# Will this change to a Trainium2 kernel pass its check?

The kernel runs 3 model parts in a row (falcon, hunyuan, whisper) on the 8 cores of one Trainium2 chip. It is written with Tile and Bass and kept as a source tree under src/, which a build step joins into one file. The check builds it, runs it in the instruction-level simulator with the race detector on, and compares the outputs with a reference. The source before the change passes.

## The change

~~~diff
--- a/src/common/memory_map.py
+++ b/src/common/memory_map.py
@@ -49,8 +49,8 @@
     "gate": (0, 5.5, "h_co", "h_norm"), "w_down": (5.5, 16.5, "h_norm", "h_down"), "hid": (22, 9, "h_up", "h_down"),
     "part": (31, 8.25, "h_down", "h_down"), "u3": (31, 4.5, "h_up", "h_up"), "xb": (35.5, 2.0625, "h_up", "h_up"),
     "t4": (39.25, 5.5, "h_down", "h_down"), 
-    "recv": (48, 11, "h_up", "w_self"), "recv4": (202, 2.75, "h_up", "w_self"), "recv5": (44.75, 2.75, "h_up", "w_self"), "o": (172, 2.0625, "h_up", "w_self"), "gated": (174.0625, 1.375, "h_up", "w_self"),
-    "gsl": (175.4375, 0.6875, "h_norm", "w_self"),
+    "recv": (48, 11, "h_up", "w_self"), "recv4": (202, 2.75, "h_up", "w_self"), "recv5": (44.75, 2.75, "h_up", "w_self"), "o": (172, 2.0625, "h_up", "w_self"),
+    "gsl": (175.4375, 0.6875, "h_norm", "w_self"), "t4_late": (189, 5.5, "w_self", "w_self"),
 }
 WHISPER = {
     "x": (162.75, 2.75, "h_up", "w_self"), "rows": (165.5, 4, "h_up", "w_mlp"),
--- a/src/hunyuan/layer.py
+++ b/src/hunyuan/layer.py
@@ -157,10 +157,11 @@
 def down(L):
     D, F, guest = down_matmul, down_finish, L.fill.emit
     run_steps(
-        (D, L, 0), (D, L, 1), (F, L, 0, True), (D, L, 2), (guest,), (D, L, 3), (guest, 2), (D, L, 4), (guest, 2), (D, L, 5),
+        (D, L, 0), (D, L, 1), (D, L, 2), (F, L, 0, True), (guest,), (D, L, 3), (guest, 2), (D, L, 4), (guest, 2), (D, L, 5),
         (F, L, 1), (guest,), (F, L, 2), (guest, 3),
     )
-def finish_rest(L):
-    for tt in range(3, NT):
-        down_finish(L, tt, on_pe=True)
+def finish_rest(L, *tts):
+    L.t4 = Ring(L, "t4", [128, 4, SL], F32, 2, "t4_late")
+    for tt in tts:
+        down_finish(L, tt)
 
--- a/src/hunyuan/mlp.py
+++ b/src/hunyuan/mlp.py
@@ -43,7 +43,6 @@
     L.u3 = Ring(L, "u3", [128, 8, HALF], F32, 3)
     L.t4 = Ring(L, "t4", [128, 4, SL], F32, 2)
     L.o = L.sb("o", [128, NT, SL], BF16, "o")
-    L.gated = L.sb("gated", [128, 2, SL], F32, "gated")
 @scoped
 def prepare_up(L, k0, k1):
     nc = L.nc
@@ -95,8 +94,8 @@
     scatter(L, L.recv[tt][:], part[:].rearrange("p (s n) -> p s n", n=SL), alone=tt == NT - 1)
 @scoped
 def down_finish(L, tt, on_pe=False):
-    bank, scratch = (L.bank("sum", [128, SL], F32)[:], L.gated) if on_pe else (None, L.t4.next())
-    finish_sums(L, L.o[:, tt, :], L.recv[tt], L.x2tok[:, tt, :], L.gsl[:], bank, scratch[:])
+    bank = L.bank("sum", [128, SL], F32)[:] if on_pe else None
+    finish_sums(L, L.o[:, tt, :], L.recv[tt], L.x2tok[:, tt, :], L.gsl[:], bank, L.t4.next()[:])
     if tt == 0:
         L.x_next.send(L.o[:, tt, :])
         L.nc.sync.dma_start(out=L.out[0:128, :], in_=L.x_next.all_rows())
--- a/src/whisper/layer.py
+++ b/src/whisper/layer.py
@@ -50,11 +50,12 @@
     L.exchange.reserve([host.out_rows.buffer()])
     L.exchange.open(receive_buffers(L, Shelf(L, "rec")), 10)
     self_attention(L)
-    finish_rest(host)
+    finish_rest(host, 3, 4)
     late_fills(L)
     L.kv = CrossKV(L)
     L.fill.emit(PLAN["e1"])
     self_output(L)
+    finish_rest(host, 5)
     collect_rows(host)
     L.fill.emit(PLAN["e2"])
 def cross_attend(L, host):
~~~

## Review

The diff moves the adds of token tiles 3 to 5 onto a new tile pair t4_late at offset 189 with lifetime w_self, and removes the tile gated. What does src/common/memory_map.py place around 189 to 194.5, and what do the lifetime names mean there?

~~~text
$ cat -n src/common/memory_map.py | sed -n '1,80p'
1	from src.common.types import KB
2	SBUF_BYTES = 207 * KB + 512
3	PHASES = (
4	    "f_ln", "f_att0", "f_att1", "f_up0", "f_down0", "f_up1", "f_down1", "f_tail", "f_end",
5	    "h_qkv", "h_att", "h_out", "h_cq", "h_co", "h_norm", "h_up", "h_down",
6	    "w_self", "w_cross", "w_mlp",
7	)
8	class Region:
9	    def __init__(self, lo, size, first, last):
10	        self.lo, self.size, self.used = int(lo), int(size), 0
11	        self.first, self.last = PHASES.index(first), PHASES.index(last)
12	def regions_of(layer, table):
13	    return {f"{layer}.{name}": Region(lo * KB, size * KB, first, last) for name, (lo, size, first, last) in table.items()}
14	FALCON = {
15	    "w_q": (0, 8, "f_ln", "f_att1"), "w_k": (8, 8, "f_ln", "f_att1"), "w_v": (16, 8, "f_ln", "f_att1"),
16	    "qk": (24, 8, "f_ln", "f_att1"), "v": (32, 4.5, "f_ln", "f_att1"), "alibi": (36.5, 16, "f_ln", "f_att1"),
17	    "w_o": (52.5, 64, "f_ln", "f_att1"),
18	    "early": (116.5, 32, "f_ln", "f_ln"),
19	    "neg": (148.5, 12, "f_ln", "f_att1"), "weights": (160.5, 6, "f_ln", "f_att1"), "wT": (166.5, 6, "f_ln", "f_att1"),
20	    "hag01": (172.5, 16, "f_ln", "f_att0"), "hag2": (188.5, 8, "f_ln", "f_att1"),
21	    "ln": (196.5, 2, "f_ln", "f_ln"), "keep": (198.5, 7.5, "f_ln", "f_end"),
22	    "x2_0": (116.5, 4, "f_att1", "f_down0"), "x2_1": (120.5, 4, "f_att1", "f_end"),
23	    "xn2": (124.5, 2, "f_att1", "f_up0"), "send2": (126.5, 4, "f_att0", "f_up0"),
24	    "b_down": (130.5, 2, "f_att1", "f_up0"), "b_o": (196.5, 2, "f_att0", "f_up0"),
25	    "w_up0": (132.5, 16, "f_att0", "f_up1"), "w_up1": (0, 16, "f_up0", "f_up1"), "w_down": (16, 32, "f_up0", "f_tail"),
26	    "h2_0": (172.5, 16, "f_att1", "f_up0"), "h2_1": (52.5, 16, "f_up0", "f_up1"),
27	    "hid_0": (188.5, 8, "f_up0", "f_down0"), "hid_1": (68.5, 8, "f_up1", "f_tail"),
28	    "stage": (76.5, 16, "f_down0", "f_end"), "parts": (94.5, 16, "f_down0", "f_end"),
29	    "rows": (148.5, 2, "f_down0", "f_end"), "sum4": (168.5, 8, "f_down0", "f_tail"),
30	}
31	HUNYUAN = {
32	    "x_lo": (176.5, 11, "f_down0", "h_qkv"), "x_hi": (52.5, 5.5, "f_down1", "h_qkv"), "x_own": (124.5, 2.75, "f_down0", "h_out"),
33	    "w_q": (48, 3.78125, "f_down1", "h_qkv"), "w_k": (11, 3.78125, "f_down1", "h_qkv"), "w_v": (188.5, 3.78125, "f_down1", "h_qkv"),
34	    "w_mod01": (127.25, 11, "f_down1", "f_down1"), "w_mod2": (140.75, 5.5, "f_down1", "h_qkv"),
35	    "b_qkv": (118.625, 1.03125, "f_down1", "h_qkv"), "late": (146.25, 1, "f_down1", "h_out"), "keep": (194, 4.5, "f_down1", "h_down"), "heads": (110.5, 8.09375, "f_down1", "h_att"),
36	    "xh": (0, 11, "f_down1", "h_qkv"), "hT": (16, 16.5, "f_end", "h_qkv"),
37	    "zn": (36, 2.75, "f_end", "h_out"), "z": (43.5, 4.125, "f_end", "h_out"), "text": (127.25, 13.5, "f_tail", "h_out"),
38	    "pt": (176.5, 13.5, "h_att", "h_att"), "mix": (190, 2.0625, "h_att", "h_att"),
39	    "Kall": (94.25, 8, "h_qkv", "h_co"), "Vall": (102.25, 5.5625, "h_qkv", "h_co"), "mixg": (78.5, 5.5, "h_qkv", "h_out"),
40	    "w_o0123": (150.5, 22, "f_end", "h_out"), "w_o4": (59, 5.5, "f_end", "h_out"), "w_o5": (38.75, 2.75, "f_end", "h_out"),
41	    "w_cq": (0, 30.25, "h_att", "h_cq"), "w_co01": (48, 11, "h_att", "h_co"), "w_co23": (64.5, 11, "h_att", "h_co"),
42	    "w_co4": (59, 5.5, "h_cq", "h_co"), "w_co5": (75.5, 2.75, "h_cq", "h_co"),
43	    "keep2": (198.5, 3.5, "h_qkv", "h_down"),
44	    "mixT": (30.5, 2.0625, "h_out", "h_out"), "u": (33, 3, "h_out", "h_out"),
45	    "xpT": (113.3125, 4.125, "h_out", "h_up"), "x1T": (117.4375, 4.125, "h_out", "h_co"), "x1b": (121.5625, 2.0625, "h_out", "h_cq"),
46	    "cross": (30.5, 17.4375, "h_cq", "h_norm"), "w_mod345": (127.25, 16.5, "h_cq", "h_co"), "w_up": (146.25, 16.5, "h_cq", "h_up"),
47	    "qc": (78.5, 3, "h_cq", "h_co"), "cT": (81.5, 2.0625, "h_cq", "h_norm"), "x2rows": (83.5625, 2.75, "h_cq", "h_up"),
48	    "rall": (86.3125, 3, "h_cq", "h_up"), "x2tok": (89.3125, 2.0625, "h_cq", "w_self"), "cAll": (176.5, 16.5, "h_cq", "h_up"),
49	    "gate": (0, 5.5, "h_co", "h_norm"), "w_down": (5.5, 16.5, "h_norm", "h_down"), "hid": (22, 9, "h_up", "h_down"),
50	    "part": (31, 8.25, "h_down", "h_down"), "u3": (31, 4.5, "h_up", "h_up"), "xb": (35.5, 2.0625, "h_up", "h_up"),
51	    "t4": (39.25, 5.5, "h_down", "h_down"), 
52	    "recv": (48, 11, "h_up", "w_self"), "recv4": (202, 2.75, "h_up", "w_self"), "recv5": (44.75, 2.75, "h_up", "w_self"), "o": (172, 2.0625, "h_up", "w_self"), "gated": (174.0625, 1.375, "h_up", "w_self"),
53	    "gsl": (175.4375, 0.6875, "h_norm", "w_self"),
54	}
55	WHISPER = {
56	    "x": (162.75, 2.75, "h_up", "w_self"), "rows": (165.5, 4, "h_up", "w_mlp"),
57	    "w_k": (91.5, 6.25, "h_up", "w_self"), "w_v": (97.75, 6.25, "h_up", "w_self"), "w_q": (104, 6.25, "h_up", "w_self"),
58	    "gb_a": (110.25, 2.5, "h_up", "w_self"), "gb_cm": (142.5, 2.5, "h_up", "w_self"), "w_o": (138.75, 3.75, "h_up", "w_self"),
59	    "w_ck": (117.5, 6.25, "h_up", "w_cross"), "mem": (123.75, 15, "h_up", "w_cross"),
60	    "w_cq": (146.25, 6.25, "h_down", "w_cross"), "w_cv": (152.5, 6.25, "h_down", "w_cross"), "w_co": (158.75, 3.75, "h_down", "w_cross"),
61	    "w_up": (176.5, 12.5, "h_down", "w_mlp"), "w_down": (48, 12.5, "w_cross", "w_mlp"),
62	    "memT": (0, 15, "w_self", "w_cross"), "Vaug": (15, 7.5, "w_self", "w_cross"), "KTp": (22.5, 4.5, "w_self", "w_cross"),
63	    "act_self": (78.5, 8.25, "h_down", "w_self"),
64	    "rec": (27, 15.75, "w_self", "w_mlp"), "act": (60.5, 18, "w_self", "w_mlp"), "act2": (78.5, 3.5, "w_cross", "w_mlp"),
65	    "pT": (189, 5.75, "w_cross", "w_cross"),
66	    "const": (169.5, 2.5, "h_up", "w_mlp"), "keep": (194.75, 3, "w_self", "w_mlp"),
67	}
68	PROGRAM = {"const": (206, 1.5, "f_ln", "w_mlp")}
69	REGIONS = {
70	    **regions_of("falcon", FALCON), **regions_of("hunyuan", HUNYUAN), **regions_of("whisper", WHISPER), **regions_of("program", PROGRAM),
71	}
72	PSUM = {
73	    "falcon": {"acc": (0, 1), "s": (2, 3, 4), "pt": (5, 6), "o": (7,), "mlp": (0, 2, 1, 3), "sum": (7, 6), "warm": (7,)},
74	    "hunyuan": {
75	        "cond": (5,), "mod01": (6,), "heads": (7,), "mod2": (7,), "warm": (7,),
76	        "ln": (0, 1, 2), "qk": (3, 4), "v": (5, 6), "turn": (7,),
77	        "early_max": ((0, 1, 2), (3, 4, 5)), "late_max": ((0, 1, 2), (0, 1, 5)), "max": (0, 1), "scores": (2, 4), "row": (7,), "pv": (6,),
78	        "text": (6, 1), "text_kv": (4, 5), "late_vectors": (6,), "residual": (1, 2), "mix": (3,), "text_gain": (6,), "o": (0, 1, 2),
79	        "cq": (0, 1), "rms": (2,), "cross": (3, 4, 7, 3, 0, 1, 4, 7), "turn_p": (5,), "cross_pv": (6,), "mix2": (2,),
80	        "co": (0, 1, 7), "mod345": (3,), "mean": (3,), "gate": (5, 6, 5), "var": (4,), "bias_up": (7,),
~~~

The diff places t4_late at 189 to 194.5 KB; lines 1 to 80, from before the change, place at some of those bytes, among others, hunyuan.keep (194, last phase h_down), hunyuan.cAll (176.5 to 193, last h_up) and whisper.pT (189, w_cross); phases are indexed names. From the second diff file: how do down, finish_rest and the guest fills order these steps in src/hunyuan/layer.py?

~~~text
$ cat -n src/hunyuan/layer.py | sed -n '100,170p'
100	    residual_base(L)
101	    turn_mix(L, 0)
102	    text_gain(L)
103	    text_share(L)
104	    keep_warm(L, 2)
105	    turn_mix(L, 1)
106	    for g in range(0, KT, 4):
107	        o_group(L, g)
108	def cross(L):
109	    L.rstd = L.keep("rstd", [128, OWN])
110	    L.m345, L.part345 = L.keep("m345", [128, 8, 33]), L.keep("part345", [128, 33])
111	    L.qc = L.sb("qc", [E, H, OWN], BF16, "qc")
112	    L.cT = L.sb("cT", [128, 2, KT, HALF], BF16, "cT")
113	    L.x2rows = L.sb("x2rows", [OWN, D], BF16, "x2rows")
114	    L.rall = L.sb("rall", [128, 8, OWN], F32, "rall")
115	    L.x2tok = L.sb("x2tok", [128, NT, SL], BF16, "x2tok")
116	    L.cAll = Ring(L, "cAll", [128, 8, KT, HALF], BF16, 2).all()
117	    L.exchange.open([L.m345, *L.cAll, L.rall, L.x2tok], 6)
118	    L.x2T = L.xpT
119	    alloc_cross(L)
120	    load_co(L, behind=L.Vall[:])
121	    load_mod345_up(L)
122	    L.host.out_rows[-1].store()
123	    run_steps(
124	        (cq_group, L, 0), (add_b_co, L), (cq_group, L, 1), (cq_norm, L, 0), (cq_group, L, 2), (cq_norm, L, 1), (cross_scores, L, 0),
125	        (cq_group, L, 3), (cq_norm, L, 2), (cross_scores, L, 1), (cross_turn, L, 0), (cross_scores, L, 2),
126	        (cross_values, L, 0), (cq_norm, L, 3), (cross_turn, L, 1), (cross_scores, L, 3), (cross_values, L, 1), (cross_turn, L, 2),
127	        (keep_warm, L, 2, "mix2"), (turn_mix2, L, 0, 5), (cross_values, L, 2), (cross_turn, L, 3), (co_part, L, 0, 5),
128	        (cross_values, L, 3), (turn_mix2, L, 5, 8), (mod345, L), (co_part, L, 5, 8), (turn_mix2, L, 8, KT), (keep_warm, L, 1, "var"),
129	        (co_part, L, 8, KT),
130	    )
131	    mod_finish(L, L.m345[:, :, 2 * KT:3 * KT], L.modT[:, 3 * KT:4 * KT], L.cols("b_mod", 3 * KT, KT))
132	    split_gate(L)
133	def second_norm(L):
134	    centre(L)
135	    for g in (0, 4, 8):
136	        gate_rows(L, g)
137	    for k0, k1 in ((0, 3), (3, KT)):
138	        send(L, L.cAll[0][:, :, k0:k1, :], L.cT[:, 0, k0:k1, :], repeat="R p m t -> S p R m t")
139	    spread(L)
140	    gather(L, L.rall[:], L.rstd[:])
141	    send(L, L.cAll[1][:], L.cT[:, 1, :, :], repeat="R p m t -> S p R m t")
142	    load_down(L, behind=L.rall[:])
143	    L.nc.scalar.preload_act_table(ACT.Gelu_apprx_tanh)
144	    mod_finish(L, L.m345[:, :, 0:2 * KT], L.modT[:, KT:3 * KT], L.cols("b_mod", KT, 2 * KT))
145	    prepare_up(L, 0, KT)
146	    own_gate(L)
147	def up(L):
148	    alloc_ffn(L)
149	    up_first(L, lambda: residual_rows(L))
150	    L.recv = Ring(L, "recv", [128, 8, SL], BF16, NT - 2).all()
151	    L.recv += [L.sb("recv", [128, 8, SL], BF16, region) for region in ("recv4", "recv5")]
152	    L.out_rows = Rows(L, 128, T - 128)
153	    L.x_next.reserve()
154	    L.exchange.open(L.recv, NT)
155	    for ht in range(HT):
156	        up_second(L, ht)
157	def down(L):
158	    D, F, guest = down_matmul, down_finish, L.fill.emit
159	    run_steps(
160	        (D, L, 0), (D, L, 1), (F, L, 0, True), (D, L, 2), (guest,), (D, L, 3), (guest, 2), (D, L, 4), (guest, 2), (D, L, 5),
161	        (F, L, 1), (guest,), (F, L, 2), (guest, 3),
162	    )
163	def finish_rest(L):
164	    for tt in range(3, NT):
165	        down_finish(L, tt, on_pe=True)
~~~

The table of src/common/memory_map.py gives places but not the accesses. From the third diff file: where does src/hunyuan/mlp.py allocate the tiles part, t4 and o?

~~~text
$ cat -n src/hunyuan/mlp.py | sed -n '1,80p'
1	from src.common.arena import Ring
2	from src.common.elementwise import add, gelu, mul, repeated, split_bf16
3	from src.common.exchange import scatter
4	from src.common.matmul import accumulate, contract, turn_blocks
5	from src.common.mlp import finish_sums
6	from src.common.ordering import scoped
7	from src.common.ownership import own_columns, tokens_to_columns
8	from src.common.pipeline import Step
9	from src.common.types import ALU, AXIS, BF16, F32
10	from src.hunyuan.config import D, HALF, HT, KT, NT, OWN, SL
11	def split_gate(L):
12	    nc = L.nc
13	    L.gate = L.sb("gate", [128, D], F32, "gate")
14	    L.m5 = L.keep("m5", [128, KT, 2], BF16)
15	    split_bf16(nc.vector, L.m5[:, :, 0], L.m5[:, :, 1], L.modT[:, 3 * KT:4 * KT])
16	@scoped
17	def gate_rows(L, g):
18	    nc = L.nc
19	    n = min(4, KT - g)
20	    ps = L.bank("gate", [128, 4, 128], F32, g // 4)
21	    for i in range(n):
22	        contract(nc, ps[:, i, :], [(L.m5[:, g + i, j:j + 1].to_broadcast([128, 128]), L.ident[:]) for j in range(2)])
23	    nc.scalar.copy(L.gate[:, 128 * g:128 * (g + n)], ps[:, 0:n, :].rearrange("p a b -> p (a b)"))
24	@scoped
25	def own_gate(L):
26	    L.gsl = L.sb("gsl", [128, SL], F32, "gsl")
27	    own_columns(L, L.gsl[:], L.gate[:])
28	@scoped
29	def residual_rows(L):
30	    nc = L.nc
31	    gb = L.keep("gb5", [128, KT])
32	    mul(nc, gb[:], L.modT[:, 3 * KT:4 * KT], L.cols("b_down", 0, KT))
33	    xb = L.sb("xb", [128, KT, OWN], BF16, "xb")
34	    add(nc, xb[:], L.x2T[:], repeated(gb[:], OWN))
35	    for i, (m0, m1) in enumerate(((0, 6), (6, KT))):
36	        tp = L.bank("rows", [128, 8, 128], BF16, i)
37	        turn_blocks(L, tp[0:OWN], [xb[:, m, :] for m in range(m0, m1)])
38	        nc.scalar.copy(L.x2rows[:, 128 * m0:128 * m1], tp[0:OWN, 0:m1 - m0, :].rearrange("p a b -> p (a b)"))
39	    tokens_to_columns(L, L.x2tok[:], L.x2rows[:])
40	def alloc_ffn(L):
41	    L.hid = L.sb("hid", [128, HT, NT, 128], BF16, "hid")
42	    L.part = Ring(L, "part", [128, D], BF16, 3)
43	    L.u3 = Ring(L, "u3", [128, 8, HALF], F32, 3)
44	    L.t4 = Ring(L, "t4", [128, 4, SL], F32, 2)
45	    L.o = L.sb("o", [128, NT, SL], BF16, "o")
46	    L.gated = L.sb("gated", [128, 2, SL], F32, "gated")
47	@scoped
48	def prepare_up(L, k0, k1):
49	    nc = L.nc
50	    if k0 == 0:
51	        s3 = L.s3 = L.keep("s3", [128, KT, 2], BF16)
52	        split_bf16(nc.vector, s3[:, :, 0], s3[:, :, 1], L.modT[:, KT:2 * KT])
53	        L.bps = L.bank("bias_up", [128, HT, 2], F32)
54	        L.bup = L.keep("bup", [128, HT])
55	    for kt in range(k0, k1):
56	        accumulate(nc, [
57	            (L.bps[:, ht, :], L.wup[:, kt, 128 * ht:128 * ht + 128], L.s3[:, kt, :], ht == 0 and kt == 0, kt == KT - 1)
58	            for ht in range(HT)
59	        ])
60	        nc.vector.tensor_scalar(L.wup[:, kt, :], L.wup[:, kt, :], L.modT[:, 2 * KT + kt:2 * KT + kt + 1], None, ALU.mult)
61	    if k1 == KT:
62	        nc.vector.tensor_reduce(L.bup[:], L.bps[:], AXIS.X, ALU.add)
63	        add(nc, L.bup[:], L.bup[:], L.cols("b_up", 0, HT))
64	def up_pair(L, half, ht, k):
65	    return L.wup[:, k, 128 * ht:128 * ht + 128], L.cAll[half][:, :, k, :]
66	def up_finish(L, up, hf, ht):
67	    nc = L.nc
68	    u = L.u3.next()
69	    mul(nc, u[:], up[:], L.rall[:, :, HALF * hf:HALF * hf + HALF])
70	    dst = L.hid[:, ht, 3 * hf:3 * hf + 3, :].rearrange("p i (r j) -> p r i j", r=8)
71	    gelu(nc, dst, u[:].rearrange("p r (i j) -> p r i j", j=16), L.bup[:, ht:ht + 1])
72	@scoped
73	def up_first(L, meanwhile):
74	    ups = [L.bank("up", [128, 8, HALF], F32, ht) for ht in range(HT)]
75	    for k in range(KT):
76	        for ht in range(HT):
77	            contract(L.nc, ups[ht][:], [up_pair(L, 0, ht, k)], opens=k == 0, closes=k == KT - 1)
78	    meanwhile()
79	    for ht in range(HT):
80	        up_finish(L, ups[ht], 0, ht)
~~~

In the new down order of src/hunyuan/layer.py, F 0 follows D 2 instead of preceding it, and src/hunyuan/mlp.py allocates t4, part and o in alloc_ffn (lines 40 to 46); its lines past 80 were not shown. What do down_matmul and down_finish touch there?

~~~text
$ cat -n src/hunyuan/mlp.py | sed -n '81,118p'
81	@scoped
82	def up_second(L, ht):
83	    up = L.bank("up", [128, 8, HALF], F32, ht)
84	    contract(L.nc, up[:], [up_pair(L, 1, ht, k) for k in range(KT)])
85	    up_finish(L, up, 1, ht)
86	@scoped
87	def down_matmul(L, tt):
88	    part, steps = L.part.next(), []
89	    for i, (c0, c1) in enumerate(((0, 512), (512, 1024), (1024, D))):
90	        bank = L.bank("down", [128, 512], F32, (tt % 2 if tt < NT - 1 else 0, i))
91	        ps, pairs = bank[:, 0:c1 - c0], [(L.hid[:, ht, tt, :], L.wdn[:, ht, c0:c1]) for ht in range(HT)]
92	        empty = lambda c0=c0, c1=c1, ps=ps: L.nc.scalar.copy(part[:, c0:c1], ps)
93	        steps.append(Step(bank, ps, pairs, empty, [part] if c1 == D else []))
94	    L.pipelines.run("hunyuan_down", steps, [L.hid, *L.wdn.tiles()])
95	    scatter(L, L.recv[tt][:], part[:].rearrange("p (s n) -> p s n", n=SL), alone=tt == NT - 1)
96	@scoped
97	def down_finish(L, tt, on_pe=False):
98	    bank, scratch = (L.bank("sum", [128, SL], F32)[:], L.gated) if on_pe else (None, L.t4.next())
99	    finish_sums(L, L.o[:, tt, :], L.recv[tt], L.x2tok[:, tt, :], L.gsl[:], bank, scratch[:])
100	    if tt == 0:
101	        L.x_next.send(L.o[:, tt, :])
102	        L.nc.sync.dma_start(out=L.out[0:128, :], in_=L.x_next.all_rows())
103	def collect_rows(L):
104	    parts = L.out_rows.buffer().rearrange("(t p) (r n) -> r p t n", p=128, r=8)
105	    L.out_rows.collect(lambda r: parts[r], L.o[:, 1:, :])
~~~

The import at line 5 of src/hunyuan/mlp.py takes finish_sums from src/common/mlp.py, which down_finish calls with a bank or with none. What does finish_sums read and write with and without a bank, on which engines, and how large must the scratch tile be?

~~~text
$ cat -n src/common/mlp.py | sed -n '1,40p'
1	from src.common.elementwise import add, mul
2	from src.common.matmul import contract
3	from src.common.types import N_CORES
4	def sum_on_pe(L, bank, parts):
5	    contract(L.nc, bank, [(L.ident[:], parts[:, r, :]) for r in range(N_CORES)])
6	    return bank
7	def sum_on_dve(nc, scratch, parts):
8	    add(nc, scratch, parts[:, 0:4, :], parts[:, 4:8, :])
9	    add(nc, scratch[:, 0:2, :], scratch[:, 0:2, :], scratch[:, 2:4, :])
10	    add(nc, scratch[:, 0, :], scratch[:, 0, :], scratch[:, 1, :])
11	    return scratch[:, 0, :]
12	def finish_sums(L, out, parts, residual, gate=None, bank=None, scratch=None):
13	    nc = L.nc
14	    total = sum_on_dve(nc, scratch, parts) if bank is None else sum_on_pe(L, bank, parts)
15	    if gate is not None:
16	        mul(nc, scratch[:, 1, :], total, gate)
17	        total = scratch[:, 1, :]
18	    return add(nc, out, total, residual)
~~~

The fourth diff file calls finish_rest twice around self_output and late_fills. What surrounds these calls in src/whisper/layer.py: which tiles are allocated and which exchange is opened before finish_rest, and when does collect_rows take the output rows?

~~~text
$ cat -n src/whisper/layer.py | sed -n '1,80p'
1	from src.common.arena import Shelf
2	from src.common.types import BF16, F32, P
3	from src.common.vectors import Columns
4	from src.hunyuan.layer import finish_rest
5	from src.hunyuan.mlp import collect_rows
6	from src.whisper.config import COLS, COLUMNS, D, EPS, GH, HALF, PAD, PLAN, T
7	from src.whisper.constants import causal_masks, core_parity, early_fills, finish_masks, late_fills
8	from src.whisper.cross_attn import cross_attention, cross_maxima, cross_output, cross_queries
9	from src.whisper.cross_kv import CrossKV
10	from src.whisper.layernorm import input_moments, input_root, input_rows, input_turned, ln_gathered
11	from src.whisper.mlp import mlp
12	from src.whisper.plan import alloc_vectors, first_section, section_after_norm_c, small_sections
13	from src.whisper.self_attn import project_k, project_q, project_v, self_attention, self_output
14	def receive_buffers(L, rec):
15	    shared = []
16	    for name, n in (("recs_f", 3), ("recmA", 1), ("recmB", 2)):
17	        t = rec.tile(name, [128, 8 * n * HALF + n * PAD], BF16)
18	        L.nc.gpsimd.memset(t[:, 8 * n * HALF:], 0.0)
19	        setattr(L, name, t)
20	        shared.append(t)
21	    L.recs = L.recs_f[:, 0:24 * HALF].rearrange("p (r c) -> p r c", r=8)
22	    for name, shape, dt in (
23	        ("rec1", [T, 8, 86], F32), ("mrec", [T, GH], F32), ("orec", [128, GH, HALF], BF16),
24	        ("rec2", [T, 8, 86], F32),
25	        ("recd0", [T, 8, COLS // 2], BF16), ("recd1", [T, 8, COLS // 2], BF16), ("recf", [T, 8, COLS], BF16),
26	    ):
27	        t = rec.tile(name, shape, dt)
28	        setattr(L, name, t)
29	        shared.append(t)
30	    L.recd = (L.recd0[:], L.recd1[:])
31	    return shared
32	def load(L):
33	    L.passed, L.const = {}, Shelf(L, "const")
34	    L.cols = Columns(L.const.tile("cols", [P, sum(COLUMNS.values())], F32), COLUMNS)
35	    alloc_vectors(L)
36	    first_section(L)
37	def start(L, x, host):
38	    L.x, L.eps = x.x(D), L.eps_of[EPS]
39	    L.act = Shelf(L, "act_self")
40	    L.nc.scalar.preload_act_table_set("natural_log_exp_and_others")
41	    core_parity(L)
42	    causal_masks(L)
43	    early_fills(L)
44	    for unit in (
45	        input_moments, input_root, input_rows, input_turned, lambda L: small_sections(L, host.recv),
46	        project_k, project_v, project_q, finish_masks,
47	    ):
48	        host.fill.add(unit, L)
49	def self_attend(L, host):
50	    L.exchange.reserve([host.out_rows.buffer()])
51	    L.exchange.open(receive_buffers(L, Shelf(L, "rec")), 10)
52	    self_attention(L)
53	    finish_rest(host)
54	    late_fills(L)
55	    L.kv = CrossKV(L)
56	    L.fill.emit(PLAN["e1"])
57	    self_output(L)
58	    collect_rows(host)
59	    L.fill.emit(PLAN["e2"])
60	def cross_attend(L, host):
61	    hT = ln_gathered(L, L.rec1, L.gb_c, L.perm[:], "c")
62	    section_after_norm_c(L)
63	    host.out_rows.store()
64	    cross_queries(L, hT)
65	    diag = cross_maxima(L)
66	    cross_attention(L, diag)
67	    cross_output(L)
68	def mlp_and_store(L):
69	    mlp(L, ln_gathered(L, L.rec2, L.gb_m, L.ident[0:T, 0:T], "m"))
70	    L.exchange.close()
~~~

The diff shows that finish_rest builds Ring(L, "t4", ..., 2, "t4_late") on each of its two calls in self_attend, while Region at memory_map line 10 sets used to 0; down_finish now sums on DVE except where on_pe is true, as in F 0. Where are Ring, regions and used defined, and where are these names used?

~~~text
$ grep -rnE 'class Ring|class Shelf|\.used|REGIONS|t4\b|def sb\b|def keep\b|def next\b|finish_rest|down_finish|\.first\b|\.last\b|self_attend\b|begin_phase|def phase|PHASES' src
src/hunyuan/layer.py:15:    alloc_ffn, down_finish, down_matmul, gate_rows, own_gate, prepare_up, residual_rows, split_gate, up_first, up_second,
src/hunyuan/layer.py:158:    D, F, guest = down_matmul, down_finish, L.fill.emit
src/hunyuan/layer.py:163:def finish_rest(L):
src/hunyuan/layer.py:165:        down_finish(L, tt, on_pe=True)
src/hunyuan/mlp.py:44:    L.t4 = Ring(L, "t4", [128, 4, SL], F32, 2)
src/hunyuan/mlp.py:97:def down_finish(L, tt, on_pe=False):
src/hunyuan/mlp.py:98:    bank, scratch = (L.bank("sum", [128, SL], F32)[:], L.gated) if on_pe else (None, L.t4.next())
src/whisper/layer.py:4:from src.hunyuan.layer import finish_rest
src/whisper/layer.py:49:def self_attend(L, host):
src/whisper/layer.py:53:    finish_rest(host)
src/schedule.py:36:    whisper.self_attend(W, host=H)
src/common/show_map.py:4:from src.common.memory_map import PHASES, REGIONS, SBUF_BYTES
src/common/show_map.py:7:    at, i = 0, PHASES.index(phase)
src/common/show_map.py:8:    live = sorted((r.lo, r.lo + r.size, name) for name, r in REGIONS.items() if r.first <= i <= r.last)
src/common/show_map.py:14:            r = REGIONS[name]
src/common/show_map.py:15:            print(f"  {lo / KB:8.2f} {hi / KB:8.2f}   {name} ({PHASES[r.first]} .. {PHASES[r.last]})")
src/common/show_map.py:18:    for phase in sys.argv[1:] or PHASES:
src/common/arena.py:1:from src.common.memory_map import PHASES, REGIONS, check_map
src/common/arena.py:10:        self.enter(PHASES[0])
src/common/arena.py:12:        self.now = PHASES.index(first), PHASES.index(last or first)
src/common/arena.py:17:        r, need = REGIONS[region], bytes_of(shape, dtype)
src/common/arena.py:19:        assert r.first <= self.now[1] and self.now[0] <= r.last, f"{name}: {region} does not live in {PHASES[self.now[0]]}"
src/common/arena.py:20:        r.used = max(r.used, at + need)
src/common/arena.py:26:        slack = {name: (r.size, r.used) for name, r in REGIONS.items() if r.size - r.used >= KB}
src/common/arena.py:28:class Shelf:
src/common/arena.py:30:        self.L, self.used = L, dict.fromkeys(regions, 0)
src/common/arena.py:32:        region = next((r for r, used in self.used.items() if used + size <= self.L.size_of(r)), None)
src/common/arena.py:33:        assert region, f"no {size} bytes left in {self.used}"
src/common/arena.py:34:        at, self.used[region] = self.used[region], self.used[region] + size
src/common/arena.py:40:class Ring:
src/common/arena.py:44:    def next(self):
src/common/arena.py:52:    def next(self):
src/common/memory_map.py:3:PHASES = (
src/common/memory_map.py:10:        self.lo, self.size, self.used = int(lo), int(size), 0
src/common/memory_map.py:11:        self.first, self.last = PHASES.index(first), PHASES.index(last)
src/common/memory_map.py:51:    "t4": (39.25, 5.5, "h_down", "h_down"), 
src/common/memory_map.py:69:REGIONS = {
src/common/memory_map.py:87:    names = list(REGIONS)
src/common/memory_map.py:89:        ra = REGIONS[a]
src/common/memory_map.py:92:            rb = REGIONS[b]
(49 lines in all)
~~~

The grep shows used is a maximum at arena.py line 20, and that line 19 asserts a phase window. Two t4_late rings at one address, and the earlier keep and cAll and the later pT tiles at those bytes, are open hazards. How does src/common/arena.py create tiles and place them?

~~~text
$ cat -n src/common/arena.py | sed -n '1,75p'
1	from src.common.memory_map import PHASES, REGIONS, check_map
2	from src.common.types import KB, P, bytes_of
3	BANK_BYTES = 2048
4	class Arena:
5	    def __init__(self, tc, stack):
6	        check_map()
7	        self.sbuf = stack.enter_context(tc.sbuf_pool(name="arena", bufs=1))
8	        self.psum = stack.enter_context(tc.psum_pool(name="banks", bufs=1))
9	        self.serial = 0
10	        self.enter(PHASES[0])
11	    def enter(self, first, last=None):
12	        self.now = PHASES.index(first), PHASES.index(last or first)
13	    def unique(self, name):
14	        self.serial += 1
15	        return f"{name}_{self.serial}"
16	    def tile(self, name, shape, dtype, region, at=0):
17	        r, need = REGIONS[region], bytes_of(shape, dtype)
18	        assert at % 32 == 0 and at + need <= r.size, f"{name}: {at} + {need} bytes do not fit into {region} ({r.size})"
19	        assert r.first <= self.now[1] and self.now[0] <= r.last, f"{name}: {region} does not live in {PHASES[self.now[0]]}"
20	        r.used = max(r.used, at + need)
21	        return self.sbuf.tile(shape, dtype, name=self.unique(name), offset=r.lo + at)
22	    def bank(self, name, shape, dtype, bank):
23	        assert shape[0] <= P and BANK_BYTES * bank + bytes_of(shape, dtype) <= 8 * BANK_BYTES, (name, shape, bank)
24	        return self.psum.tile(shape, dtype, name=self.unique(name), offset=BANK_BYTES * bank)
25	    def close(self):
26	        slack = {name: (r.size, r.used) for name, r in REGIONS.items() if r.size - r.used >= KB}
27	        assert not slack, f"(bytes, used): {slack}"
28	class Shelf:
29	    def __init__(self, L, *regions):
30	        self.L, self.used = L, dict.fromkeys(regions, 0)
31	    def take(self, size):
32	        region = next((r for r, used in self.used.items() if used + size <= self.L.size_of(r)), None)
33	        assert region, f"no {size} bytes left in {self.used}"
34	        at, self.used[region] = self.used[region], self.used[region] + size
35	        return region, at
36	    def tile(self, name, shape, dtype):
37	        return self.L.sb(name, shape, dtype, *self.take(bytes_of(shape, dtype)))
38	    def ring(self, name, shape, dtype, n):
39	        return Ring(self.L, name, shape, dtype, n, *self.take(n * bytes_of(shape, dtype)))
40	class Ring:
41	    def __init__(self, L, name, shape, dtype, n, region=None, at=0):
42	        self.L, self.name, self.shape, self.dtype = L, name, shape, dtype
43	        self.n, self.region, self.at, self.turn = n, region or name, at, 0
44	    def next(self):
45	        at, self.turn = self.at + self.turn % self.n * bytes_of(self.shape, self.dtype), self.turn + 1
46	        return self.L.sb(self.name, self.shape, self.dtype, self.region, at)
47	    def all(self):
48	        return [self.next() for _ in range(self.n)]
49	class BankRing:
50	    def __init__(self, L, use, shape, dtype):
51	        self.L, self.use, self.shape, self.dtype, self.turn = L, use, shape, dtype, 0
52	    def next(self):
53	        i, self.turn = self.turn % len(self.L.banks(self.use)), self.turn + 1
54	        return self.L.bank(self.use, self.shape, self.dtype, i)
~~~

The same grep puts the call of self_attend at src/schedule.py line 36; memory_map line 35 gives hunyuan.keep the last phase h_down. Which phase is entered around that call, and what runs before and after in program order?

~~~text
$ cat -n src/schedule.py | sed -n '1,60p'
1	from src.common.handover import ColumnsHandOver, RowsHandOver
2	from src.common.program import Layer
3	from src.falcon import layer as falcon
4	from src.hunyuan import layer as hunyuan
5	from src.whisper import layer as whisper
6	def run(program):
7	    F, H, W = (Layer(program, name, out) for name, out in zip(("falcon", "hunyuan", "whisper"), program.outs))
8	    x1 = RowsHandOver(H, ("x_lo", "x_hi"), (4, 2), 1408, "x_own")
9	    x2 = ColumnsHandOver(W, "x", 96, 176)
10	    enter = program.arena.enter
11	    enter("f_ln", "f_up0")
12	    falcon.start(F, x1)
13	    falcon.first_half(F)
14	    enter("f_down0")
15	    falcon.down(F, 0)
16	    enter("f_up1")
17	    falcon.up(F, 1)
18	    enter("f_down1")
19	    hunyuan.start(H, x1, x2, host=F)
20	    falcon.down(F, 1)
21	    enter("h_qkv", "h_att")
22	    hunyuan.attention(H)
23	    enter("h_out")
24	    hunyuan.output(H)
25	    enter("h_cq", "h_co")
26	    hunyuan.cross(H)
27	    enter("h_norm")
28	    hunyuan.second_norm(H)
29	    enter("h_up")
30	    whisper.load(W)
31	    hunyuan.up(H)
32	    enter("h_down")
33	    whisper.start(W, x2, host=H)
34	    hunyuan.down(H)
35	    enter("w_self")
36	    whisper.self_attend(W, host=H)
37	    enter("w_cross")
38	    whisper.cross_attend(W, host=H)
39	    enter("w_mlp")
40	    whisper.mlp_and_store(W)
41	    program.close()
~~~

Phases at schedule.py lines 32 to 37 fit t4_late, and Ring.next takes a new tile in one of n slots by turns, and its address meets the asserts of arena lines 18 and 19; release is not shown. Open: F 0 sends after D 2, and recv 5 is read after self_output. From scatter at hunyuan/mlp.py line 3: how does src/common/exchange.py count arrivals and pick semaphores?

~~~text
$ cat -n src/common/exchange.py | sed -n '1,80p'
1	from concourse import bass
2	from concourse.libnrt import TRN2_NUM_CORES_PER_NODE, PhysicalAddress, get_dma_mask_from_physical, logical_to_physical_core_id
3	from src.common.types import CHIP, ENG, N_CORES
4	class Exchange:
5	    def __init__(self, tc):
6	        self.tc, self.nc, self.block, self.cc, self.reserved = tc, tc.nc, None, None, []
7	    def reserve(self, buffers, sends=1):
8	        self.reserved.append((buffers, sends))
9	    def open(self, buffers, sends, counted=False):
10	        self.close()
11	        for more, n in self.reserved:
12	            buffers, sends = [*buffers, *more], sends + n
13	        self.reserved.clear()
14	        shared = list({b.tensor.name: b[:] for b in buffers}.values())
15	        self.block = self.tc.collective(replica_groups=CHIP, shared_outs=shared, sems=sends + counted)
16	        self.cc = self.block.__enter__()
17	        self.count_sem = self.cc.sems[-1] if counted else None
18	        self.left, self.counted, self.sources = list(self.cc.sems[:sends]), 0, []
19	    def close(self):
20	        if self.block is not None:
21	            assert not self.left, f"{len(self.left)} sends of the block were not made"
22	            if self.sources:
23	                self.cc.wait_inc(self.count_sem, self.counted, acquire_for_writing=self.sources, block_collective=True)
24	            self.block.__exit__(None, None, None)
25	            self.block = None
26	    def take_sem(self):
27	        return self.left.pop(0)
28	class Batch:
29	    def __init__(self, L):
30	        self.exchange, self.sem, self.inc = L.exchange, L.exchange.take_sem(), 0
31	    def send(self, out, in_, counted=False, **pattern):
32	        x = self.exchange
33	        how = {"local_sem": x.count_sem} if counted else {}
34	        self.inc += x.cc.remote_dma_broadcast_einops(out, in_, remote_sem=self.sem, **how, **pattern)
35	        if counted:
36	            x.counted += x.nc.gpsimd.remote_dma_broadcast_local_sem_inc
37	            x.sources.append(in_)
38	    def wait(self, buffers, alone=False):
39	        self.exchange.cc.wait_inc(self.sem, self.inc, acquire=buffers, block_collective=alone)
40	def send(L, out, in_, alone=False, **pattern):
41	    batch = Batch(L)
42	    batch.send(out, in_, **pattern)
43	    batch.wait([out], alone)
44	def gather(L, out, in_):
45	    send(L, out, in_, repeat="R p f -> S p R f")
46	def scatter(L, out, in_, alone=False):
47	    send(L, out, in_, alone, rearrange="R p S f -> S p R f")
48	ARMS = 2 * TRN2_NUM_CORES_PER_NODE
49	def rank_of(arm):
50	    return arm.logical % N_CORES
51	def core_at(arm, rank):
52	    logical = (arm.logical - rank_of(arm) + rank) % TRN2_NUM_CORES_PER_NODE
53	    return PhysicalAddress.from_phys(logical_to_physical_core_id(logical, arm.node_id_4, trn_type="TRN2"))
54	def engines_to(source, target):
55	    return get_dma_mask_from_physical(source.phys, target.phys)
56	def to_rank_0(L, slot, in_, acquire, store=None):
57	    x, sem, arrive = L.exchange, L.exchange.take_sem(), {}
58	    for arm in x.tc.SwitchCoreId([ENG.Pool, ENG.SP] if store else [ENG.Pool], n=ARMS):
59	        rank, root = rank_of(arm), core_at(arm, 0)
60	        masks = {r: engines_to(core_at(arm, r), root) for r in range(N_CORES)}
61	        arrive.setdefault(rank, sum(m.bit_count() for m in masks.values()))
62	        assert arrive[rank] == sum(m.bit_count() for m in masks.values())
63	        x.cc.remote_dma(slot(rank), in_, remote_sem=sem, pid=root.pnc, routing_id=root.rid, dma_engine_mask=masks[rank])
64	        if rank == 0:
65	            x.cc.wait_inc(sem, arrive[rank], acquire=acquire)
66	            if store:
67	                store()
68	def on_rank_0(L, store):
69	    for arm in L.tc.SwitchCoreId([ENG.SP], n=ARMS):
70	        if rank_of(arm) == 0:
71	            store()
72	def to_partner(L, moves, acquire):
73	    x, sem, share = L.exchange, L.exchange.take_sem(), 16 // len(moves)
74	    for arm in x.tc.SwitchCoreId([ENG.Pool], n=ARMS):
75	        peer = core_at(arm, rank_of(arm) ^ 1)
76	        assert engines_to(arm.pa, peer) == 0xFFFF, "the cores of a pair reach each other over every engine"
77	        x.cc.remote_dma_fused([
78	            bass.RemoteDMATransfer(
79	                dma_engine_mask=((1 << share) - 1) << (share * i), srcs=[bass.Src(in_)],
80	                dsts=[bass.Dst(out, rid=peer.rid, pnc=peer.pnc, write_sem=sem.sem)],
~~~

Each Batch pops its own semaphore (exchange.py lines 26 to 39), so other sends of the same block cannot meet the wait of recv 5; x_next.send now pops after D 2's send. The bank of F 0 is still open. From L.bank at hunyuan/mlp.py lines 90 and 98: which PSUM banks do sum and down take, and does check_map admit t4_late?

~~~text
$ cat -n src/common/memory_map.py | sed -n '74,125p'
74	    "hunyuan": {
75	        "cond": (5,), "mod01": (6,), "heads": (7,), "mod2": (7,), "warm": (7,),
76	        "ln": (0, 1, 2), "qk": (3, 4), "v": (5, 6), "turn": (7,),
77	        "early_max": ((0, 1, 2), (3, 4, 5)), "late_max": ((0, 1, 2), (0, 1, 5)), "max": (0, 1), "scores": (2, 4), "row": (7,), "pv": (6,),
78	        "text": (6, 1), "text_kv": (4, 5), "late_vectors": (6,), "residual": (1, 2), "mix": (3,), "text_gain": (6,), "o": (0, 1, 2),
79	        "cq": (0, 1), "rms": (2,), "cross": (3, 4, 7, 3, 0, 1, 4, 7), "turn_p": (5,), "cross_pv": (6,), "mix2": (2,),
80	        "co": (0, 1, 7), "mod345": (3,), "mean": (3,), "gate": (5, 6, 5), "var": (4,), "bias_up": (7,),
81	        "up": (0, 1, 2, 3, 4, 5), "rows": (6, 7), "down": ((0, 1, 2), (3, 4, 5)), "sum": (6,),
82	    },
83	    "whisper": {"k0": (0,), "k1": (1,), "k2": (2,), "t0": (3,), "S0": (4,), "S0a": (4,), "S0b": (5,), "S1": (6,), "S1a": (6,), "S1b": (7,)},
84	}
85	INTERLEAVED = ((("falcon", ("mlp",)), ("hunyuan", ("cond", "mod01", "heads"))),)
86	def check_map():
87	    names = list(REGIONS)
88	    for i, a in enumerate(names):
89	        ra = REGIONS[a]
90	        assert ra.lo % 32 == 0 and ra.lo + ra.size <= SBUF_BYTES, a
91	        for b in names[i + 1:]:
92	            rb = REGIONS[b]
93	            together = ra.first <= rb.last and rb.first <= ra.last
94	            shared = ra.lo < rb.lo + rb.size and rb.lo < ra.lo + ra.size
95	            assert not (together and shared), f"{a} and {b} overlap"
96	    banks = lambda layer, uses: {b for use in uses for b in PSUM[layer][use]}
97	    for host, guest in INTERLEAVED:
98	        assert not banks(*host) & banks(*guest), f"{host} and {guest} share a bank"
~~~

Line 81 of memory_map shows sum on bank 6 and down on banks 0 to 5; lines 91 to 95 refuse regions that overlap in bytes while their lifetimes meet, and the table has no other region on t4_late's bytes in w_self. Open: D 2 reuses D 0's banks (tt % 2) without F 0's wait for recv 0 between. From Step, imported at hunyuan/mlp.py line 8: what in src/common/pipeline.py guards a refilled bank and the filled part?

~~~text
$ cat -n src/common/pipeline.py | sed -n '1,80p'
1	from src.common.matmul import contract
2	PAIRS = 3
3	class Step:
4	    def __init__(self, bank, out, pairs, empty, finished=(), frees=()):
5	        self.bank, self.out, self.pairs, self.empty, self.finished, self.frees = bank, out, pairs, empty, finished, frees
6	class Pipelines:
7	    def __init__(self, tc):
8	        self.tc, self.nc, self.turn = tc, tc.nc, 0
9	        self.sems = [[tc.alloc_semaphore(f"pipe_{what}{i}") for what in ("summed", "emptied")] for i in range(PAIRS)]
10	    def run(self, name, steps, reads, constants=()):
11	        summed, emptied = self.sems[self.turn % PAIRS]
12	        self.turn += 1
13	        nc, n = self.nc, len(steps)
14	        last = {id(step.bank): i for i, step in enumerate(steps)}
15	        before = [max((j for j in range(i) if steps[j].bank is step.bank), default=None) for i, step in enumerate(steps)]
16	        done = {
17	            (emptied, i + 1): [*step.finished, *([step.bank] if last[id(step.bank)] == i else [])] for i, step in enumerate(steps)
18	        }
19	        done |= {(summed, i + 1): [*step.frees] for i, step in enumerate(steps)}
20	        done[emptied, n].extend(constants)
21	        done[summed, n].extend(reads)
22	        done = {key: tiles for key, tiles in done.items() if tiles}
23	        with self.tc.tile_critical(name=name, done=done):
24	            for i, step in enumerate(steps):
25	                if before[i] is not None:
26	                    nc.tensor.wait_ge(emptied, before[i] + 1)
27	                contract(nc, step.out, step.pairs).then_inc(summed, 1)
28	                nc.scalar.wait_ge(summed, i + 1)
29	                step.empty().then_inc(emptied, 1)
~~~

pipeline.py lines 10 to 29 show the guard: each run takes one of three semaphore pairs, and done ties bank and part to emptied counts; how a pair is cleared was not shown. D 0, D 1, D 2 take three different pairs and F 0 still precedes D 3. With clearing and tile release left open, does the changed kernel pass the check?

## Verdict

1. The change puts F 0 after D 2, moves the sums of tiles 3 to 5 from PE to DVE, puts their scratch in t4_late and finishes tile 5 after self_output.
2. Memory: recv4 gives 8 x SL x 2 bytes = 2.75 KB, so SL = 176; a t4 tile is 4 x 176 x 4 = 2816 bytes, two fill 5.5 KB. t4_late is 189 to 194.5. In w_self, w_up ends at 189 and whisper.keep starts at 194.75; cAll ends with h_up, hunyuan.keep with h_down, pT starts in w_cross (memory_map 35, 48, 61, 65, 66). check_map admits it. The second Ring reuses the offset legally (arena 16 to 21). Release of the earlier tiles was not read; it is likely tracked by Tile.
3. PSUM: sum is bank 6, down banks 0 to 5. D 2 refills D 0's banks without F 0 between; done ties each bank to emptied (pipeline 16 to 23), and D 5 already refills D 4's set with no F between.
4. Scratch: sum_on_dve fills four rows before row 1 is reused. F 0 and F 2 share a t4 slot, both on DVE.
5. Sends: each pops its own semaphore; recv 5 at 44.75 lies above rec, which ends at 42.75.
6. Open, weighing most: pair clearing once PE no longer sums recv 3 to 5. Tile likely orders it. Passing is likely.

Forecast: passes.

## The check

~~~text
tile_stack_falcon_hunyuan_whisper.py: 50 modules, 2985 lines
Relative error of output 0 in the simulator: 4.727e-03
Relative error of output 1 in the simulator: 5.481e-03
Relative error of output 2 in the simulator: 7.037e-03
1 passed
~~~

## What the pass rests on

The check passed with errors of 4.727e-03, 5.481e-03 and 7.037e-03, which does not show why. The changed order keeps F 0, which calls x_next.send, before the first guest unit. From ColumnsHandOver at schedule.py line 9: where in src/common/handover.py is x reserved, allocated and sent, and what orders a reader of it?

~~~text
$ cat -n src/common/handover.py | sed -n '1,80p'
1	from src.common.exchange import Batch, gather
2	from src.common.ownership import SHARE, tokens_to_all
3	from src.common.types import BF16, N_CORES, P
4	class RowsHandOver:
5	    HALF = 1024
6	    def __init__(self, layer, regions, chunks, cols, own_region):
7	        self.layer, self.regions, self.chunks, self.cols, self.own_region = layer, regions, chunks, cols, own_region
8	        self.x = {}
9	    def tile(self, t):
10	        c = 0
11	        while t >= self.chunks[c]:
12	            t, c = t - self.chunks[c], c + 1
13	        return self.x[c][:, t, :]
14	    def reserve(self, c, batches=1):
15	        self.x[c] = self.layer.sb("x", [P, self.chunks[c], self.cols], BF16, self.regions[c])
16	        if c == 0:
17	            self.own = self.layer.sb("x_own", [SHARE * sum(self.chunks), self.cols], BF16, self.own_region)
18	        self.layer.exchange.reserve([self.x[c]], batches)
19	        self.batch, self.sent = None, []
20	    def send(self, c, rows, lo, width):
21	        n_tiles, at = self.chunks[c], SHARE * sum(self.chunks[:c])
22	        self.batch = self.batch or Batch(self.layer)
23	        for h in range(2):
24	            c0 = self.HALF * h + lo
25	            n = min(width, self.cols - c0)
26	            if n > 0:
27	                src = rows[64 * h:64 * h + SHARE * n_tiles, :n]
28	                tokens_to_all(self.batch, self.x[c][:, :, c0:c0 + n], src, counted=True)
29	                self.sent.append(slice(c0, c0 + n))
30	                self.layer.nc.vector.tensor_copy(self.own[at:at + SHARE * n_tiles, c0:c0 + n], src)
31	    def finish(self, c, alone=False):
32	        self.batch.wait([self.x[c][:, t, cols] for t in range(self.chunks[c]) for cols in self.sent], alone)
33	        self.batch, self.sent = None, []
34	class ColumnsHandOver:
35	    def __init__(self, layer, region, rows, width):
36	        self.layer, self.region, self.rows, self.width = layer, region, rows, width
37	    def reserve(self):
38	        self.buffer = self.layer.sb("x", [P, N_CORES, self.width], BF16, self.region)
39	        self.layer.exchange.reserve([self.buffer])
40	    def send(self, part):
41	        gather(self.layer, self.buffer[:], part)
42	    def all_rows(self):
43	        return self.buffer[:].rearrange("p r f -> p (r f)")
44	    def x(self, cols):
45	        return self.all_rows()[:self.rows, :cols]
~~~

The units added to host.fill at whisper/layer.py lines 44 to 48 begin with input_moments, and L.x is x.x(D) there. Which lines of src define the fill's emit and add, and which lines read L.x or define input_moments and input_rows?

~~~text
$ grep -rnE 'def emit|class Fill|def add\(|L\.x\b|def input_|\.x_next|bn_stats|units' src
src/main.py:7:def input_shard_spec():
src/hunyuan/config.py:15:def input_shard_spec():
src/hunyuan/output.py:13:        turn_blocks(L, bank, [L.x.own[:, P * m:P * m + P] for m in range(m0, m1)])
src/hunyuan/layer.py:23:    L.x, L.x_next, L.host = x, x_next, host
src/hunyuan/layer.py:59:    load_o(L, L.x.tile(5)[:, 1023:1024], last=True)
src/hunyuan/layer.py:153:    L.x_next.reserve()
src/hunyuan/mlp.py:100:        L.x_next.send(L.o[:, tt, :])
src/hunyuan/mlp.py:101:        L.nc.sync.dma_start(out=L.out[0:128, :], in_=L.x_next.all_rows())
src/hunyuan/attn.py:21:    L.units = [Unit(L, half, head, mixes[half]) for half in range(2) for head in range(2)]
src/hunyuan/attn.py:23:    u, cut = L.units[n], 512 if n < 2 else 384
src/hunyuan/attn.py:31:    nc, u, row, neg = L.nc, L.units[n], L.bank("row", [P, Q], F32), L.neg_bf.next()
src/hunyuan/attn.py:37:    u, bank = L.units[n], L.score_banks.next()
src/hunyuan/attn.py:45:    u = L.units[n]
src/hunyuan/attn.py:67:        heads_to_tokens(L, L.mixg[half][:], L.units[2 * half].mix[:], alone=half == 1)
src/hunyuan/qkv.py:38:            L.nc.vector.bn_stats(L.st[tt][:, 6 * i:6 * i + 6], L.x.tile(tt)[:, slice(*parts[i])])
src/hunyuan/qkv.py:50:    normalise(L.nc, L.xn[tt][:], L.x.tile(tt), st[:, 24:25], st[:, 26:27])
src/whisper/config.py:17:def input_shard_spec():
src/whisper/layer.py:38:    L.x, L.eps = x.x(D), L.eps_of[EPS]
src/whisper/plan.py:56:    L.stream.section("whisper_x", [mem_tiles(L, 5), head_weight(L, "w_cq")], behind=L.x)
src/whisper/layernorm.py:27:def input_moments(L):
src/whisper/layernorm.py:29:    moments(L.nc, st[:], L.mv_a[:], L.x)
src/whisper/layernorm.py:31:def input_root(L):
src/whisper/layernorm.py:33:def input_rows(L):
src/whisper/layernorm.py:35:    normalise(L.nc, L.h_a[:], L.x, L.mv_a[:, 0:1], L.rstd_a[:])
src/whisper/layernorm.py:36:def input_turned(L):
src/whisper/layernorm.py:45:    nc.vector.bn_stats(pay[:, 80:86], pb)
src/whisper/layernorm.py:49:    own_columns(L, L.x_own[:], L.x)
src/common/stream.py:12:    def emit(self, nc):
src/common/stream.py:19:    def emit(self, nc):
src/common/elementwise.py:2:def add(nc, out, a, b):
src/common/norms.py:7:        nc.vector.bn_stats(stats[:, i, :], x[:, i * cols:(i + 1) * cols])
src/common/ordering.py:18:class Fill:
src/common/ordering.py:20:        self.units = []
src/common/ordering.py:21:    def add(self, fn, *args):
src/common/ordering.py:22:        self.units.append((fn, args))
src/common/ordering.py:23:    def emit(self, n=1):
src/common/ordering.py:24:        for _ in range(min(n, len(self.units))):
src/common/ordering.py:25:            fn, args = self.units.pop(0)
src/common/ordering.py:28:        self.emit(len(self.units))
src/falcon/config.py:19:def input_shard_spec():
(50 lines in all)
~~~

handover.py lines 37 to 41 reserve x and write it only in send, and layernorm.py line 29 reads L.x in input_moments, first of the units at whisper/layer.py line 44. In the changed order F 0 sits directly before that guest. Does exchanging just these two steps make the guest read x before its arrival?

The change delays F 0 past D 2 yet keeps it ahead of the first guest. F 0 calls x_next.send, whose gather fills x on every core and makes later readers wait for it; input_moments reads L.x. With the guest first, its read has no earlier send to wait for. It should take bytes at 162.75 KB last written through another tensor, likely part of w_o0123 (150.5 to 172.5), so the kernel should fail with a bad read.

~~~diff
--- a/src/hunyuan/layer.py
+++ b/src/hunyuan/layer.py
@@ -157,7 +157,7 @@
 def down(L):
     D, F, guest = down_matmul, down_finish, L.fill.emit
     run_steps(
-        (D, L, 0), (D, L, 1), (D, L, 2), (F, L, 0, True), (guest,), (D, L, 3), (guest, 2), (D, L, 4), (guest, 2), (D, L, 5),
+        (D, L, 0), (D, L, 1), (D, L, 2), (guest,), (F, L, 0, True), (D, L, 3), (guest, 2), (D, L, 4), (guest, 2), (D, L, 5),
         (F, L, 1), (guest,), (F, L, 2), (guest, 3),
     )
 def finish_rest(L, *tts):
~~~

The run should stop at a bad read on the vector engine in input_moments of src/whisper/layernorm.py: a message of the kind "potentially conflicting with" or "uninitialized" on the tensor x, likely on several workers, before any comparison with the reference.

~~~text
tile_stack_falcon_hunyuan_whisper.py: 50 modules, 2985 lines
E   concourse.bass_interp.WorkerFailure: Worker process crashed during simulation: 2 (exit code 1)
E   Worker 2 raised RuntimeError: Attempt to read data for sbuf tensor x_789_7155 (id: 506) accessed memory that's potentially conflicting with
E     - w_o_474_4523 (debug: Some(OpDebugInfo(OpDebugInfoData { op_name: None, tensorizer_id: None, filename: Some("tile_stack_falcon_hunyuan_whisper.py"), lineno: Some(139), bass_funcname: Some("common_arena__Arena.tile"), kernel_name: Some("test_tile_stack_falcon_hunyuan_whisper:timed_kernel/down_1"), 
E    [len(self.mem_ids) = 608]
E   caused by RuntimeError: in instruction I-7393: OpDebugInfo(OpDebugInfoData { op_name: None, tensorizer_id: None, filename: Some("tile_stack_falcon_hunyuan_whisper.py"), lineno: Some(804), bass_funcname: Some("common_norms__row_stats"), kernel_name: Some("test_tile_stack_falcon_hunyuan_whisper:timed_kernel"), 
1 failed
~~~

## Why

The changed order in src/hunyuan/layer.py puts F 0 after D 2 but still ahead of the first guest. With tt == 0, down_finish calls x_next.send, whose gather fills x, and the first guest, input_moments, reads L.x. The passing run kept that order. The try exchanged just F 0 and this guest, and worker 2 stopped in row_stats of src/common/norms.py, reading x from bytes potentially conflicting with w_o_474_4523. The runs do not isolate the rest of the change: F 0 behind D 2, the place of t4_late at 189 to 194.5 KB, the sums of tiles 3 to 5 on DVE, and the late finish of tile 5. In these runs the kernel held with the send of x emitted before the first guest that reads it, and failed with that guest emitted first.

Read before the verdict: src/common/memory_map.py:1-80, src/hunyuan/layer.py:100-170, src/hunyuan/mlp.py:1-80, src/hunyuan/mlp.py:81-118, src/common/mlp.py:1-40, src/whisper/layer.py:1-80, src/common/arena.py:1-75, src/schedule.py:1-60, src/common/exchange.py:1-80, src/common/memory_map.py:74-125, src/common/pipeline.py:1-80.
